# Will this change to a Trainium2 kernel pass its check?

The kernel runs 3 model parts in a row (lintf, moonenc, read2) on the 8 cores of one Trainium2 chip. It is written with Tile and Bass and kept as a source tree under src/, which a build step joins into one file. The check builds it, runs it in the instruction-level simulator with the race detector on, and compares the outputs with a reference. The source before the change passes.

## The change

~~~diff
--- a/src/lintf/loads.py
+++ b/src/lintf/loads.py
@@ -3,8 +3,9 @@
 from src.lintf import config as C
 def _col(c, ins, name, at, n):
     return c.raw[:, at : at + n], ins[name].rearrange("(p j) -> p j", p=P)
-def first(L, c, ins):
-    x = ins["x"]
+def loads(L, c, ins, pid):
+    x, own = ins["x"], ins["x"].rearrange("(i s r) c -> s i r c", s=8, r=16)[bass.ds(pid, 1)]
+    wo = ins["w_o"].rearrange("(r p) c -> p r c", p=P)
     by_dim = "(p j) c -> p j c"
     out = {f"l.x{i}": (L.x[:, i, :], x[i * P : (i + 1) * P, :]) for i in range(C.TILES)}
     for n, w in (("q", L.wq), ("k", L.wk), ("v", L.wv)):
@@ -16,12 +17,7 @@
         "l.b_k": _col(c, ins, "b_k", C.B_QK + 1, 1),
         "l.b_v": (c.bv[:], ins["b_v"][:].partition_broadcast(P)),
     }
-    return out
-def rest(L, c, ins, pid):
-    own = ins["x"].rearrange("(i s r) c -> s i r c", s=8, r=16)[bass.ds(pid, 1)]
-    wo = ins["w_o"].rearrange("(r p) c -> p r c", p=P)
-    by_dim = "(p j) c -> p j c"
-    return {
+    return out | {
         "l.xo": (L.xo[:], own.rearrange("s i r c -> (s i) r c")),
         "l.b_o": (c.rows[C.ROW_O : C.ROW_O + 1, :], ins["b_o"][None, :]),
         "l.wo0": (L.wo[:, :4, :], wo[:, :4, :]),
--- a/src/lintf/program.py
+++ b/src/lintf/program.py
@@ -1,6 +1,7 @@
 from src.common import banks, exchange, warm
 from src.common.names import AF
 from src.lintf import merge, mix, mlp, norm1, project
+from src.moonenc import program as moonenc
 from src.moonenc.project import tables
 from src.read2 import fill
 from src.read2.config import WINDOWS
@@ -47,6 +48,7 @@
     merge.normed(K)
     merge.turned(K)
     merge.spread(K)
+    moonenc.prepare(K)
     K.act.preload_act_table(AF.Gelu_apprx_tanh)
     spin(5, 14)
     mlp.up(K, 0)
--- a/src/moonenc/attend.py
+++ b/src/moonenc/attend.py
@@ -10,11 +10,11 @@
         mm.turn(pe, K.c.ident, [(out[:, i * P : (i + 1) * P], x[:, 3 * n + i, 52:104]) for i in range(3)]).then_inc(T.peB, 1)
     mm.turn(pe, K.c.ident, [(q[:, i * P : (i + 1) * P], x[:, i, 0:52]) for i in range(6)]).then_inc(T.peB, 1)
     dve.wait_ge(T.peB, l * C.PE_B + 1)
-    dve.tensor_copy(M.kT[:, :384], k0[:, :384]).then_inc(T.dvB, 1)
+    dve.tensor_copy(M.kT[:52, :384], k0[:, :384]).then_inc(T.dvB, 1)
     act.wait_ge(T.peB, l * C.PE_B + 2)
-    act.activation(M.kT[:, 384:], k1[:, :384], AF.Copy).then_inc(T.acB, 1)
+    act.activation(M.kT[:52, 384:], k1[:, :384], AF.Copy).then_inc(T.acB, 1)
     dve.wait_ge(T.peB, l * C.PE_B + 3)
-    dve.tensor_copy(M.qT[:], q[:, :768]).then_inc(T.dvB, 1)
+    dve.tensor_copy(M.qT[:52], q[:, :768]).then_inc(T.dvB, 1)
 def moved(l, i):
     on_act = sum(t <= i for t in C.ON_ACT)
     return l * len(C.ON_ACT) + on_act, l * (6 - len(C.ON_ACT)) + i + 1 - on_act
@@ -94,7 +94,6 @@
         out_of_psum(K, l, i)
         if i:
             values(K, l, i - 1)
-        spin(2)
     values(K, l, C.TILES - 1)
     divided(K, l)
     K.act.preload_act_table(AF.Gelu_apprx_tanh)
--- a/src/moonenc/plan.py
+++ b/src/moonenc/plan.py
@@ -19,8 +19,8 @@
         self.hT = z.put("hT", [KP, KB, OWN], BF)
         self.hM = z.put("hM", [KP + 1, KB, OWN], BF)
         self.qkv = z.put("qkv", [OWN, 8, 3, 52], BF)
-        self.qT = z.put("qT", [52, 768], BF)
-        self.kT = z.put("kT", [52, 768], BF)
+        self.qT = z.put("qT", [P, 768], BF)
+        self.kT = z.put("kT", [P, 768], BF)
         self.tmp = z.put("tmp", [OWN, 4, 2, 8, 16], F32)
         z.at -= 4096
         self.pr = z.put("pr", [P, 2, 768], BF)
--- a/src/moonenc/program.py
+++ b/src/moonenc/program.py
@@ -5,14 +5,19 @@
 from src.moonenc import config as C
 from src.read2 import fill
 from src.read2.config import WINDOWS
+def prepare(K):
+    K.pool.memset(K.m.hM[96:, 3, :], 1.0).then_inc(K.mm.vec, 1)
+    for n, t in enumerate((K.m.qT, K.m.kT)):
+        K.pool.wait_ge(K.mm.vec, 4 + n)
+        K.pool.memset(t[:], 0.0).then_inc(K.mm.vec, 1)
 def run(K):
     M, T = K.m, K.mm
     def spin(bank, count):
         warm.spin(K.pe, K.c.ident, banks.bank(K.pairs, bank), count)
     K.pool.wait_ge(K.lm.sent, 16 * 9)
-    K.pool.memset(M.hM[96:, 3, :], 1.0).then_inc(T.vec, 1)
+    K.pool.sem_inc(T.vec, 1)
     for e in (K.pe, K.act, K.dve):
-        e.wait_ge(T.vec, 4)
+        e.wait_ge(T.vec, 7)
     fill.wait_all(K, K.pe, WINDOWS[0].stop)
     for l in range(2):
         K.dve.wait_ge(K.lm.y if l == 0 else T.dvC, 1 if l == 0 else C.DV_C)
--- a/src/order.py
+++ b/src/order.py
@@ -1,12 +1,13 @@
 EARLY = ("l.g_a", "l.b_a", "l.b_q", "l.b_k")
-FIRST = ("l.x0", "l.x1", "l.x2", "l.x3", "l.x4", "l.x5", "l.wq", "l.wk", "l.wv", "l.b_v")
+OWN = ("l.xo", "m.cos", "m.sin")
 REST = (
-    "l.xo", "l.b_o", "l.wo0", "l.wo1", "l.g_m", "l.b_m", "l.b_mup", "l.wu", "l.wd", "l.b_mdown",
-    "m.g_a0", "m.g_m0", "m.g_a1", "m.g_m1", "m.cos", "m.sin", "m.b_dn", "m.wq0", "m.wk0", "m.wv0", "m.wo0",
-    ("lm", "land_mix", 16), "m.up0", "m.b_up0", ("lm", "land_h2", 16), "m.dn0", "r.tab0", ("lm", "land_p0", 16), "r.tab1",
+    "l.x0", "l.x1", "l.x2", "l.x3", "l.x4", "l.x5", "l.wq", "l.wk", "l.wv", "l.b_v",
+    "l.b_o", "l.wo0", "l.wo1", "l.g_m", "l.b_m", "l.b_mup", "l.wu", "l.wd", "l.b_mdown",
+    "m.g_a0", "m.g_m0", "m.g_a1", "m.g_m1", "m.b_dn", "m.wq0", "m.wk0", "m.wv0", "m.wo0",
+    ("lm", "land_mix", 16), "m.up0", "m.b_up0", ("lm", "land_h2", 16), "m.dn0", "r.tab0", "r.tab1",
     ("lm", "land_p3", 16), "r.tab2", ("mm", "land_qkv0", 16), "r.tab3", "m.wq1", "m.wk1", "m.wv1",
-    ("mm", "land_mix0", 16), "r.tab4", "r.tab5", ("mm", "peC", 2), "m.wo1", ("mm", "peC", 7), "m.up1", "m.b_up1", ("mm", "peC", 8), "m.dn1",
-    ("mm", "land_qkv1", 16), "r.gate", "r.up", "r.wd", "r.g_m", "r.g_out",
+    ("mm", "land_mix0", 16), "r.tab4", ("mm", "peC", 2), "m.wo1", ("mm", "peC", 7), "m.up1", "m.b_up1", ("mm", "peC", 8), "m.dn1",
+    ("mm", "land_qkv1", 16), "r.tab5", "r.gate", "r.up", "r.wd", "r.g_m", "r.g_out",
 )
-N = {name: n for n, name in enumerate(EARLY + FIRST + tuple(x for x in REST if isinstance(x, str)))}
+N = {name: n for n, name in enumerate(EARLY + OWN + tuple(x for x in REST if isinstance(x, str)))}
 
--- a/src/schedule.py
+++ b/src/schedule.py
@@ -28,14 +28,12 @@
     K.ins = {n: {k[len(n) + 1 :]: v for k, v in ins.items() if k.startswith(n + "_")} for n in ("lintf", "moonenc", "read2")}
     return K
 def weights(K):
-    loads = lintf_loads.first(K.l, K.c, K.ins["lintf"])
-    stream.run(K.act, K, order.EARLY, order.N, loads)
-    stream.run(K.sp, K, order.FIRST, order.N, loads)
-    pid = K.sp.partition_id()
-    loads |= lintf_loads.rest(K.l, K.c, K.ins["lintf"], pid)
+    pid = K.act.partition_id()
+    loads = lintf_loads.loads(K.l, K.c, K.ins["lintf"], pid)
     loads |= moonenc_loads.loads(K.m, K.c, K.ins["moonenc"], pid)
     loads |= read2_loads.loads(K.r, K.ins["read2"])
-    stream.run(K.sp, K, order.REST, order.N, loads)
+    for queue, names in ((K.act, order.EARLY + order.OWN), (K.sp, order.REST)):
+        stream.run(queue, K, names, order.N, loads)
 def spread_results(K, y0, y1):
     K.pool.wait_ge(K.rm.land_h2, 16)
     exchange.gather(K.pool, y0[:, :, :], K.l.y[:], K.rm.land_y0, K.rm.sent, "R p f -> S R p f")
~~~

## Review

The change moves loads between queues, adds prepare with memsets of hM, qT and kT, and raises a wait on vec from 4 to 7. This look opens the moonenc plan: where do qT, kT and hM lie in the arena, and which tiles overlap them?

~~~text
$ cat -n src/moonenc/plan.py | sed -n '1,45p'
1	from src.common.arena import Zone
2	from src.common.names import BF, F32, P
3	from src.moonenc.config import D, HB, HID, KB, KP, OWN, PAD
4	class Plan:
5	    def __init__(self, nc, y):
6	        z = Zone(nc, "turnw", "m")
7	        self.w = {n: z.put("w" + n, [KP, KB, D + PAD], BF) for n in "qkvo"}
8	        self.up = z.put("up", [KP + 1, KB, HID + PAD], BF)
9	        self.dn = z.put("dn", [P, HB, D + PAD], BF)
10	        self.qkvA, self.mixA = [], []
11	        for l, (zone, at) in enumerate((("wo", 12288), ("hid", 0))):
12	            z = Zone(nc, zone, "m")
13	            self.qkvA.append(z.put(f"qkvA{l}", [P, 6, 156], BF, at=at))
14	            self.mixA.append(z.put(f"mixA{l}", [OWN, 8, 52], BF))
15	        z = Zone(nc, "keep", "m", span=21696)
16	        self.x0 = y[:, :D]
17	        self.x = z.put("x", [OWN, D], F32)
18	        self.xh = z.put("xh", [OWN, D], BF)
19	        self.hT = z.put("hT", [KP, KB, OWN], BF)
20	        self.hM = z.put("hM", [KP + 1, KB, OWN], BF)
21	        self.qkv = z.put("qkv", [OWN, 8, 3, 52], BF)
22	        self.qT = z.put("qT", [52, 768], BF)
23	        self.kT = z.put("kT", [52, 768], BF)
24	        self.tmp = z.put("tmp", [OWN, 4, 2, 8, 16], F32)
25	        z.at -= 4096
26	        self.pr = z.put("pr", [P, 2, 768], BF)
27	        self.pT = z.put("pT", [P, 2, 6, P], BF)
28	        self.mix = z.put("mix", [P, 6, 52], BF)
29	        self.mT = z.put("mT", [KP, KB, OWN], BF)
30	        self.hid = z.put("hid", [P, HB, OWN], BF)
31	        self.y = z.put("y", [OWN, D], BF)
32	        self.st = z.put("st", [OWN, 1, 6], F32)
33	        self.mv = z.put("mv", [OWN, 2], F32)
34	        self.rstd = z.put("rstd", [OWN, 1], F32)
35	        self.nm = z.put("nm", [P, 6], F32)
36	        self.rs = z.put("rs", [P, 6], F32)
37	NAMES = ("peA", "acA", "dvA", "poA", "peB", "acB", "dvB", "sc", "mx", "ex", "tn", "evd", "eva", "va", "peC", "acC", "dvC", "poC", "vec", "sent")
38	class Marks:
39	    def __init__(self, tc):
40	        for n in NAMES:
41	            setattr(self, n, tc.alloc_semaphore("m_" + n))
42	        self.land_qkv = [tc.alloc_semaphore(f"m_land_qkv{l}", fresh=True) for l in range(2)]
43	        self.land_qkv0, self.land_qkv1 = self.land_qkv
44	        self.land_mix = [tc.alloc_semaphore(f"m_land_mix{l}", fresh=True) for l in range(2)]
45	        self.land_mix0, self.land_mix1 = self.land_mix
~~~

The file src/schedule.py is where the change rewires the weight loads. This look opens it: how are plans placed, and in what order do the engines run their parts?

~~~text
$ cat -n src/schedule.py | sed -n '1,78p'
1	from types import SimpleNamespace
2	from src import order
3	from src.common import banks, exchange, stream
4	from src.common.consts import Consts
5	from src.common.names import BF
6	from src.lintf import loads as lintf_loads
7	from src.lintf import program as lintf
8	from src.lintf.plan import Marks as LintfMarks
9	from src.lintf.plan import Plan as LintfPlan
10	from src.moonenc import loads as moonenc_loads
11	from src.moonenc import program as moonenc
12	from src.moonenc.plan import Marks as MoonencMarks
13	from src.moonenc.plan import Plan as MoonencPlan
14	from src.read2 import fill
15	from src.read2 import loads as read2_loads
16	from src.read2 import program as read2
17	from src.read2.config import FILL
18	from src.read2.plan import Marks as Read2Marks
19	from src.read2.plan import Plan as Read2Plan
20	def setup(tc, ins):
21	    nc = tc.nc
22	    K = SimpleNamespace(tc=tc, nc=nc, pe=nc.tensor, act=nc.scalar, dve=nc.vector, pool=nc.gpsimd, sp=nc.sync)
23	    K.pairs, K.ring, K.c = banks.place(nc), stream.ring(tc), Consts(nc)
24	    K.made, K.end, K.end2, K.gone, K.gone2 = (tc.alloc_semaphore(n) for n in ("made", "end", "end2", "gone", "gone2"))
25	    K.l, K.lm = LintfPlan(nc), LintfMarks(tc)
26	    K.m, K.mm = MoonencPlan(nc, K.l.y), MoonencMarks(tc)
27	    K.r, K.rm = Read2Plan(nc, K.m.y), Read2Marks(tc)
28	    K.ins = {n: {k[len(n) + 1 :]: v for k, v in ins.items() if k.startswith(n + "_")} for n in ("lintf", "moonenc", "read2")}
29	    return K
30	def weights(K):
31	    loads = lintf_loads.first(K.l, K.c, K.ins["lintf"])
32	    stream.run(K.act, K, order.EARLY, order.N, loads)
33	    stream.run(K.sp, K, order.FIRST, order.N, loads)
34	    pid = K.sp.partition_id()
35	    loads |= lintf_loads.rest(K.l, K.c, K.ins["lintf"], pid)
36	    loads |= moonenc_loads.loads(K.m, K.c, K.ins["moonenc"], pid)
37	    loads |= read2_loads.loads(K.r, K.ins["read2"])
38	    stream.run(K.sp, K, order.REST, order.N, loads)
39	def spread_results(K, y0, y1):
40	    K.pool.wait_ge(K.rm.land_h2, 16)
41	    exchange.gather(K.pool, y0[:, :, :], K.l.y[:], K.rm.land_y0, K.rm.sent, "R p f -> S R p f")
42	    exchange.gather(K.pool, y1[:, :, :], K.m.y[:], K.rm.land_y1, K.rm.sent, "R p f -> S R p f")
43	    K.sp.wait_ge(K.rm.land_y0, 16)
44	    K.sp.wait_ge(K.rm.land_y1, 16)
45	    K.sp.sem_inc(K.gone, 1)
46	def placed(K):
47	    own = [getattr(K.r, n) for n in K.r.READOUT]
48	    found = []
49	    for plan in (K.c, K.l, K.m, K.r):
50	        for v in vars(plan).values():
51	            found += v if isinstance(v, list) else list(v.values()) if isinstance(v, dict) else [v]
52	    found = [t for t in found if hasattr(t, "alloc_name") and all(t is not o for o in own)]
53	    both = [K.c.ident, K.r.h2A, K.r.tab, K.r.tabT, K.r.tab4, *K.pairs]
54	    return [t[:] for t in found + K.pairs], [t[:] for t in own + both if t is not K.r.finA]
55	def run(tc, ins, outs):
56	    K = setup(tc, ins)
57	    nc = tc.nc
58	    y = [nc.dram_tensor(f"y{n}_all", [8, 96, width], BF) for n, width in ((0, 1024), (1, 416))]
59	    layers, readout_only = placed(K)
60	    with tc.tile_critical(name="layers", done={(K.end, 1): layers, (K.gone, 1): [t[:, :, :] for t in y]}):
61	        weights(K)
62	        lintf.run(K)
63	        moonenc.run(K)
64	        read2.enter(K)
65	        spread_results(K, *y)
66	        fill.wait_all(K, K.pool, len(FILL))
67	        K.pool.sem_inc(K.end, 1)
68	    for n in range(2):
69	        nc.sync.dma_start(outs[n].rearrange("(i s r) c -> s i r c", s=8, r=16), y[n][:, :, :].rearrange("s (i r) c -> s i r c", r=16))
70	    tc.no_sync_barrier()
71	    with tc.tile_critical(name="readout", done={(K.end2, 1): readout_only, (K.gone2, 1): [K.r.finA[:]]}):
72	        read2.leave(K)
73	        K.sp.wait_ge(K.rm.land_fin, 16)
74	        K.sp.sem_inc(K.gone2, 1)
75	        for mark, sends in ((K.lm.sent, 11), (K.mm.sent, 4), (K.rm.sent, 8)):
76	            K.pool.wait_ge(mark, 16 * sends)
77	        K.pool.sem_inc(K.end2, 1)
78	    nc.sync.dma_start(outs[2][:, :], K.r.finA[:])
~~~

Nothing of src/lintf/plan.py, which src/schedule.py imports, has been printed. This look opens it: at which offsets do the lintf tiles lie, and does any share bytes with the moonenc arena?

~~~text
$ cat -n src/lintf/plan.py | sed -n '1,50p'
1	from src.common.arena import Zone
2	from src.common.names import BF, F32, P
3	class Plan:
4	    def __init__(self, nc):
5	        def zone(name):
6	            return Zone(nc, name, "l")
7	        self.x = zone("x").put("x", [P, 6, 1024], BF)
8	        self.xh = zone("hid").put("xh", [P, 3, 1024], BF)
9	        self.hT = zone("norm").put("hT", [P, 8, 768], BF)
10	        z = zone("qkv")
11	        self.wq, self.wk, self.wv = (z.put(n, [P, 8, P], BF) for n in ("wq", "wk", "wv"))
12	        self.wo = zone("wo").put("wo", [P, 8, 1024], BF)
13	        z = zone("mlp")
14	        self.wd = z.put("wd", [P, 4, 1024], BF)
15	        self.wu = z.put("wu", [P, 8, 512], BF)
16	        self.h2A = zone("x").put("h2A", [P, 3, 8, 2, 8, 16], BF)
17	        self.got = zone("norm").put("got", [P, 6, 1024], BF)
18	        self.hid = zone("hid").put("hid", [P, 4, 768], BF)
19	        self.part = zone("wo").put("part", [P, 6, 1024], BF)
20	        z = zone("keep")
21	        self.qT = z.put("qT", [P, 768], BF)
22	        self.kT = z.put("kT", [P, 768], BF)
23	        self.e = z.put("e", [P, 2, 384], F32)
24	        self.xh2 = z.put("xh2", [96, 1024], BF, at=3072)
25	        z.at = 6144
26	        self.ktok = z.put("ktok", [P, 5, P], BF)
27	        self.va = z.put("va", [P, 6, 2, 65], BF)
28	        self.A = z.put("A", [P, 2, 6, P], BF)
29	        self.state = z.put("state", [P, 5, 130], BF)
30	        self.mix = z.put("mix", [P, 6, P], BF)
31	        self.mixT = z.put("mixT", [P, 8, 6, 16], BF)
32	        self.mixA = z.put("mixA", [P, 8, 96], BF)
33	        self.xo = z.put("xo", [96, 1024], BF)
34	        self.h2 = z.put("h2", [P, 6, 8, 16], BF)
35	        z.at = 21696
36	        self.x2 = z.put("x2", [96, 1024], F32)
37	        self.y = z.put("y", [96, 1024], BF)
38	        self.st = z.put("st", [P, 2, 2, 6], F32)
39	        self.mv = z.put("mv", [P, 6, 2], F32)
40	        self.rstd = z.put("rstd", [P, 6], F32)
41	        self.nmr = z.put("nmr", [P, 3], F32)
42	        self.den = z.put("den", [P, 6, 2], F32)
43	NAMES = ("pe1", "ac1", "dv1", "po1", "pe2", "ac2", "dv2", "pe3", "ac3", "dv3", "po3", "up", "hid", "dn", "pd", "pa", "sm", "bp", "bd", "ba", "bs", "y", "ready", "sent")
44	LANDS = ("mix", "h0", "h1", "h2", "p0", "p1", "p2", "p3", "b0", "b1")
45	class Marks:
46	    def __init__(self, tc):
47	        for n in NAMES:
48	            setattr(self, n, tc.alloc_semaphore("l_" + n, fresh=n == "ready"))
49	        for n in LANDS:
50	            setattr(self, "land_" + n, tc.alloc_semaphore("l_land_" + n, fresh=True))
~~~

The plans show moonenc and lintf both placed in zone keep: lintf qT, kT, e, xh2, xo and h2 lie below byte 21696, and moonenc may use up to byte 21696, so hM, qT and kT overlap lintf tiles. The sizes rest on D, OWN, KP and KB, which were not printed. What values do these constants have?

~~~text
$ cat -n src/moonenc/config.py | sed -n '1,11p'
1	D, HEADS, E, TILES, OWN, EPS = 416, 8, 52, 6, 96, 1e-5
2	KB, KP, HB = 4, 104, 13
3	HID, PAD = 1664, 16
4	SCALE = 0.138675049
5	UP = (5, 5, 3)
6	ON_ACT = (1, 4)
7	GAIN = 38
8	ROW = 64
9	PE_A, AC_A, DV_A, PO_A = 5, 5, 12, 1
10	PE_B, AC_B, DV_B = 3, 1, 4
11	PE_C, AC_C, DV_C, PO_C = 8, 5, 9, 1
~~~

The moonenc constants are D 416, OWN 96, KB 4 and KP 104. Terms give keep offsets: hM 3264 to 4032, qT 6528 to 8064, kT 8064 to 9600; lintf ktok 6144 to 7424, va 7424 to 8984 and A from 8992 overlap qT and kT. Hazards: those memsets against lintf readers, vec counts, PE operands, load queues. In the change the memsets of prepare raise vec to 4, 5 and 6, and the sem_inc in run makes it 7. Which lines of src/ increment vec or wait on it, or name sent of the lintf part?

~~~text
$ grep -rnE '\.vec\b|lm\.sent|"vec"' src
src/schedule.py:75:        for mark, sends in ((K.lm.sent, 11), (K.mm.sent, 4), (K.rm.sent, 8)):
src/moonenc/project.py:10:    pool.tensor_copy(c.cols[: C.KP, C.GAIN : C.GAIN + 16], c.raw[: C.KP, C.GAIN : C.GAIN + 16]).then_inc(M.vec, 1)
src/moonenc/project.py:11:    pool.tensor_scalar(c.turn[:, 0], c.turn_raw[:], C.SCALE, None, OP.mult).then_inc(M.vec, 1)
src/moonenc/project.py:12:    pool.tensor_copy(c.turn[:, 1], c.turn_raw[:]).then_inc(M.vec, 1)
src/moonenc/project.py:34:    dve.wait_ge(T.vec, 3)
src/moonenc/plan.py:37:NAMES = ("peA", "acA", "dvA", "poA", "peB", "acB", "dvB", "sc", "mx", "ex", "tn", "evd", "eva", "va", "peC", "acC", "dvC", "poC", "vec", "sent")
src/moonenc/program.py:12:    K.pool.wait_ge(K.lm.sent, 16 * 9)
src/moonenc/program.py:13:    K.pool.memset(M.hM[96:, 3, :], 1.0).then_inc(T.vec, 1)
src/moonenc/program.py:15:        e.wait_ge(T.vec, 4)
src/lintf/program.py:12:    exchange.credit(K.pool, K.lm.ready, K.lm.sent)
~~~

The increments of vec are three on pool at lines 10 to 12 of src/moonenc/project.py plus the memset of hM. In the change prepare follows merge.spread directly. What has pool waited on there, and which engines use xh2, xo and h2?

~~~text
$ cat -n src/lintf/merge.py | sed -n '1,74p'
1	from src.common import banks, exchange, mm, norm
2	from src.common.names import AF, OP
3	from src.common.stream import RING
4	from src.lintf import config as C
5	from src.order import N
6	def vectors(K):
7	    pool, c, M = K.pool, K.c, K.lm
8	    for n in ("g_m", "b_m", "b_mup"):
9	        pool.wait_ge(K.ring[N["l." + n] % RING], 16 * (N["l." + n] // RING + 1))
10	    pool.tensor_copy(c.cols[:, C.G_M : C.B_UP + 4], c.raw[:, C.G_M : C.B_UP + 4]).then_inc(M.po3, 1)
11	def residual(K):
12	    pe, L, c = K.pe, K.l, K.c
13	    pe.wait_ge(K.lm.ac2, 7)
14	    for n in ("xo", "b_o"):
15	        pe.wait_ge(K.ring[N["l." + n] % RING], 16 * (N["l." + n] // RING + 1))
16	    for n in range(2):
17	        at = slice(512 * n, 512 * n + 512)
18	        pairs = [(c.ident[:96, :96], L.xo[:, at]), (c.ones[0:1, :96], c.rows[C.ROW_O : C.ROW_O + 1, at])]
19	        mm.chain(pe, banks.bank(K.pairs, n)[:96, :], pairs, stop=False)
20	def sums(K):
21	    pe, L, M = K.pe, K.l, K.lm
22	    pe.wait_ge(M.land_mix, 16)
23	    for n in ("wo0", "wo1"):
24	        pe.wait_ge(K.ring[N["l." + n] % RING], 16 * (N["l." + n] // RING + 1))
25	    for n in range(2):
26	        at = slice(512 * n, 512 * n + 512)
27	        mm.chain(pe, banks.bank(K.pairs, n)[:96, :], [(L.mixA[:, r, :], L.wo[:, r, at]) for r in range(8)], start=False).then_inc(M.pe3, 1)
28	def normed(K):
29	    dve, act, pool, L, M = K.dve, K.act, K.pool, K.l, K.lm
30	    half = [banks.bank(K.pairs, n)[:96, :] for n in range(2)]
31	    st, mv, rstd, nmr = L.st[:96, 0], L.mv[:96, 0], L.rstd[:96, 0:1], L.nmr[:96, 0:1]
32	    for n in range(2):
33	        dve.wait_ge(M.pe3, 1 + n)
34	        last = norm.moments(dve, st[:, n : n + 1], half[n], 512)
35	    last.then_inc(M.dv3, 1)
36	    dve.wait_ge(M.dv3, 1)
37	    dve.bn_aggr(mv, st).then_inc(M.dv3, 1)
38	    dve.wait_ge(M.dv3, 2)
39	    dve.tensor_scalar(mv[:, 1:2], mv[:, 1:2], C.EPS, None, OP.add).then_inc(M.dv3, 1)
40	    pool.wait_ge(M.dv3, 3)
41	    norm.inverse(pool, rstd, mv[:, 1:2], K.c.half[:96]).then_inc(M.po3, 1)
42	    dve.wait_ge(M.po3, 2)
43	    norm.minus(dve, nmr, mv[:, 0:1], rstd).then_inc(M.dv3, 1)
44	    norm.center(dve, L.xh2[:, :512], half[0], mv[:, 0:1], rstd).then_inc(M.dv3, 1)
45	    act.wait_ge(M.dv3, 4)
46	    norm.center_act(act, L.xh2[:, 512:], half[1], nmr, rstd).then_inc(M.ac3, 1)
47	def turned(K):
48	    pe, act, dve, L, M, c = K.pe, K.act, K.dve, K.l, K.lm, K.c.cols
49	    pe.wait_ge(M.dv3, 5)
50	    pe.wait_ge(M.ac3, 1)
51	    x = L.xh2[:].rearrange("p (c j) -> p j c", j=8)
52	    for n, blocks in enumerate((range(5), range(5, 8))):
53	        out = banks.half(K.pairs, 2 + n)
54	        mm.turn(pe, K.c.ident, [(out[:, (j % 5) * 96 : (j % 5 + 1) * 96], x[:, j, :]) for j in blocks]).then_inc(M.pe3, 1)
55	    dve.wait_ge(M.pe3, 3)
56	    act.wait_ge(M.pe3, 4)
57	    for j in range(8):
58	        src = banks.half(K.pairs, 2 + j // 5)[:, (j % 5) * 96 : (j % 5 + 1) * 96].rearrange("p (i r) -> p i r", r=16)
59	        gain, bias = c[:, C.G_M + j : C.G_M + j + 1], c[:, C.B_M + j : C.B_M + j + 1]
60	        if j < 5:
61	            dve.tensor_scalar(L.h2[:, :, j, :], src, gain, bias, OP.mult, OP.add).then_inc(M.dv3, 1)
62	        else:
63	            act.activation(L.h2[:, :, j, :], src, AF.Identity, scale=gain, bias=bias).then_inc(M.ac3, 1)
64	    act.wait_ge(M.dv3, 5)
65	    for n in range(2):
66	        act.activation(L.x2[:, 512 * n : 512 * n + 512], banks.bank(K.pairs, n)[:96, :], AF.Copy).then_inc(M.ac3, 1)
67	def spread(K):
68	    pool, L, M = K.pool, K.l, K.lm
69	    pool.wait_ge(M.dv3, 10)
70	    pool.wait_ge(M.ac3, 4)
71	    for p, (i, n) in enumerate(C.PIECES):
72	        dst = L.h2A[:, p].rearrange("p s i j r -> p s (i j r)")
73	        src = L.h2[:, i : i + n].rearrange("p i j r -> p (i j r)")
74	        exchange.gather(pool, dst, src, getattr(M, f"land_h{p}"), M.sent, "R p f -> S p R f")
~~~

At spread pool has waited dv3 10 and ac3 4, and PE passed land_mix 16 before the sums whose results pool needs. The memsets of qT and kT overwrite ktok, va and A bytes. Which engines read ktok, va and A, and do those reads precede pe3 in engine order?

~~~text
$ cat -n src/lintf/mix.py | sed -n '1,80p'
1	from src.common import banks, exchange, mm
2	from src.common.names import AF, OP, P
3	from src.lintf import config as C
4	def scores(K, spin):
5	    pe, L, M = K.pe, K.l, K.lm
6	    pe.wait_ge(M.dv1, 33)
7	    for b, tiles in ((0, range(4)), (2, range(4, 6))):
8	        for i in tiles:
9	            tok = slice(i * P, (i + 1) * P)
10	            at = (i - tiles[0]) * P
11	            for h in range(2):
12	                rows = slice(64 * h, 64 * h + 64)
13	                out = banks.bank(K.pairs, b + h)[:, at : at + P]
14	                m = pe.matmul(out, L.kT[rows, tok], L.qT[rows, tok], start=True, stop=True, skip_group_check=True)
15	                if i == tiles[-1]:
16	                    m.then_inc(M.pe2, 1)
17	    out = banks.half(K.pairs, 4)
18	    mm.turn(pe, K.c.ident, [(out[:, c * P : (c + 1) * P], L.kT[:, c * P : (c + 1) * P]) for c in range(5)]).then_inc(M.pe2, 1)
19	    spin(3)
20	def masked(K):
21	    dve, L, M = K.dve, K.l, K.lm
22	    for n, (h, first, tiles) in enumerate(((0, 0, 4), (1, 0, 4), (0, 4, 2), (1, 4, 2))):
23	        dve.wait_ge(M.pe2, n + 1)
24	        src = banks.bank(K.pairs, n)[:, : tiles * P].rearrange("p (i t) -> p i t", t=P)
25	        mask = K.c.mask[:].unsqueeze(1).to_broadcast([P, tiles, P])
26	        dve.tensor_tensor(L.A[:, h, first : first + tiles, :], src, mask, OP.mult).then_inc(M.dv2, 1)
27	def states(K):
28	    pe, act, L, M = K.pe, K.act, K.l, K.lm
29	    act.wait_ge(M.pe2, 5)
30	    act.activation(L.ktok[:].rearrange("p c e -> p (c e)"), banks.half(K.pairs, 4)[:, : 5 * P], AF.Copy).then_inc(M.ac2, 1)
31	    pe.wait_ge(M.ac2, 1)
32	    pe.wait_ge(M.dv1, 34)
33	    for n, (bank, slots) in enumerate(((5, range(3)), (6, range(3, 5)))):
34	        for s in slots:
35	            out = banks.bank(K.pairs, bank)[:, (s - slots[0]) * 130 : (s - slots[0] + 1) * 130]
36	            last = mm.chain(pe, out, [(L.ktok[:, c, :], L.va[:, c].rearrange("p h e -> p (h e)")) for c in range(s + 1)])
37	        last.then_inc(M.pe2, 1)
38	        act.wait_ge(M.pe2, 6 + n)
39	        src = banks.bank(K.pairs, bank)[:, : len(slots) * 130].rearrange("p (s e) -> p s e", e=130)
40	        for h in range(2):
41	            rows, cols = slice(64 * h, 64 * h + 64), slice(65 * h, 65 * h + 65)
42	            act.activation(L.state[rows, slots[0] : slots[-1] + 1, cols], src[rows, :, cols], AF.Copy).then_inc(M.ac2, 1)
43	def outputs(K, spin):
44	    pe, L, M = K.pe, K.l, K.lm
45	    for g in range(2):
46	        pe.wait_ge(M.dv2, 2 + 2 * g)
47	        for i in range(3 * g, 3 * g + 3):
48	            tok = slice(i * P, (i + 1) * P)
49	            out = banks.bank(K.pairs, 7 if g == 0 else 4)[:, (i % 3) * 130 : (i % 3 + 1) * 130]
50	            if i in (1, 4):
51	                pe.wait_ge(M.ac2, 3 if i == 1 else 5)
52	            for h in range(2):
53	                last = mm.chain(pe, out[:, 65 * h : 65 * h + 65], [(L.A[:, h, i, :], L.va[:, i, h, :])], start=h == 0, stop=i == 0)
54	            if i:
55	                last = mm.chain(pe, out, [(L.qT[:, tok], L.state[:, i - 1, :])], start=False)
56	        last.then_inc(M.pe2, 1)
57	    spin(2)
58	def divided(K):
59	    dve, L, M = K.dve, K.l, K.lm
60	    for g in range(2):
61	        dve.wait_ge(M.pe2, 8 + g)
62	        tiles = slice(3 * g, 3 * g + 3)
63	        out = banks.bank(K.pairs, 7 if g == 0 else 4)[:, :390].rearrange("p (i h e) -> p i h e", i=3, h=2)
64	        den = L.den[:, tiles, :]
65	        dve.tensor_scalar(den, out[:, :, :, 64], 1e-6, None, OP.add).then_inc(M.dv2, 1)
66	        dve.wait_ge(M.dv2, 5 + 3 * g)
67	        dve.reciprocal(den, den).then_inc(M.dv2, 1)
68	        dve.wait_ge(M.dv2, 6 + 3 * g)
69	        mix = L.mix[:, tiles, :].rearrange("p i (h e) -> p i h e", h=2)
70	        dve.tensor_tensor(mix, out[:, :, :, 0:64], den.unsqueeze(3).to_broadcast([P, 3, 2, 64]), OP.mult).then_inc(M.dv2, 1)
71	def turned(K, spin):
72	    pe, act, pool, L, M = K.pe, K.act, K.pool, K.l, K.lm
73	    for g in range(2):
74	        pe.wait_ge(M.dv2, 7 + 3 * g)
75	        out = banks.half(K.pairs, g)
76	        mm.turn(pe, K.c.ident, [(out[:, n * P : (n + 1) * P], L.mix[:, 3 * g + n, :]) for n in range(3)]).then_inc(M.pe2, 1)
77	        spin(2)
78	        act.wait_ge(M.pe2, 10 + g)
79	        dst = L.mixT[:, :, 3 * g : 3 * g + 3, :].rearrange("p s i r -> p i s r")
80	        act.activation(dst, out[:, : 3 * P].rearrange("p (i s r) -> p i s r", i=3, r=16), AF.Copy).then_inc(M.ac2, 1)
~~~

PE is the reader of ktok, va and A in the printed lines 33 to 56 of src/lintf/mix.py, earlier in PE order than the pe3 increments. In src/moonenc/attend.py, which operands do the score matmuls take from qT and kT?

~~~text
$ cat -n src/moonenc/attend.py | sed -n '1,80p'
1	from src.common import banks, exchange, mm, softmax, warm
2	from src.common.names import AF, OP, P
3	from src.moonenc import config as C
4	def heads(K, l):
5	    pe, act, dve, M, T = K.pe, K.act, K.dve, K.m, K.mm
6	    x = M.qkvA[l]
7	    pe.wait_ge(T.land_qkv[l], 16)
8	    k0, k1, q = (banks.half(K.pairs, n)[:52] for n in (4, 5, 6))
9	    for n, out in enumerate((k0, k1)):
10	        mm.turn(pe, K.c.ident, [(out[:, i * P : (i + 1) * P], x[:, 3 * n + i, 52:104]) for i in range(3)]).then_inc(T.peB, 1)
11	    mm.turn(pe, K.c.ident, [(q[:, i * P : (i + 1) * P], x[:, i, 0:52]) for i in range(6)]).then_inc(T.peB, 1)
12	    dve.wait_ge(T.peB, l * C.PE_B + 1)
13	    dve.tensor_copy(M.kT[:, :384], k0[:, :384]).then_inc(T.dvB, 1)
14	    act.wait_ge(T.peB, l * C.PE_B + 2)
15	    act.activation(M.kT[:, 384:], k1[:, :384], AF.Copy).then_inc(T.acB, 1)
16	    dve.wait_ge(T.peB, l * C.PE_B + 3)
17	    dve.tensor_copy(M.qT[:], q[:, :768]).then_inc(T.dvB, 1)
18	def moved(l, i):
19	    on_act = sum(t <= i for t in C.ON_ACT)
20	    return l * len(C.ON_ACT) + on_act, l * (6 - len(C.ON_ACT)) + i + 1 - on_act
21	def scores(K, l, i):
22	    pe, M, T = K.pe, K.m, K.mm
23	    if i == 0:
24	        pe.wait_ge(T.dvB, l * C.DV_B + 2)
25	        pe.wait_ge(T.acB, l * C.AC_B + 1)
26	    if i >= 2:
27	        pe.wait_ge(T.ex, 6 * l + i - 1)
28	    for n in range(2):
29	        out = K.pairs[i % 2][:, n, :384]
30	        last = pe.matmul(out, M.qT[:, i * P : (i + 1) * P], M.kT[:, n * 384 : (n + 1) * 384], start=True, stop=True)
31	    last.then_inc(T.sc, 1)
32	def row_max(K, l, i):
33	    K.dve.wait_ge(K.mm.sc, 6 * l + i + 1)
34	    softmax.minus_max(K.dve, K.m.nm[:, i : i + 1], K.pairs[i % 2][:, :, :384]).then_inc(K.mm.mx, 1)
35	def weights(K, l, i):
36	    act, M, T = K.act, K.m, K.mm
37	    act.wait_ge(T.mx, 6 * l + i + 1)
38	    if i >= 2:
39	        act.wait_ge(T.tn, 6 * l + i - 1)
40	    pr = M.pr[:, i % 2, :].rearrange("p (n k) -> p n k", n=2)
41	    softmax.exps(act, pr, K.pairs[i % 2][:, :, :384], M.nm[:, i : i + 1], M.rs[:, i : i + 1]).then_inc(T.ex, 1)
42	def turned(K, l, i):
43	    pe, T = K.pe, K.mm
44	    pe.wait_ge(T.ex, 6 * l + i + 1)
45	    if i >= 2:
46	        a, d = moved(l, i - 2)
47	        pe.wait_ge(T.eva, a)
48	        pe.wait_ge(T.evd, d)
49	    out = banks.half(K.pairs, 4 + i % 2)
50	    pr = K.m.pr[:, i % 2, :]
51	    mm.turn(pe, K.c.ident, [(out[:, t * P : (t + 1) * P], pr[:, t * P : (t + 1) * P]) for t in range(6)]).then_inc(T.tn, 1)
52	def out_of_psum(K, l, i):
53	    T, src, dst = K.mm, banks.half(K.pairs, 4 + i % 2)[:, :768], K.m.pT[:, i % 2].rearrange("p t q -> p (t q)")
54	    engine = K.act if i in C.ON_ACT else K.dve
55	    engine.wait_ge(T.tn, 6 * l + i + 1)
56	    if i >= 2:
57	        engine.wait_ge(T.va, 6 * l + i - 1)
58	    if i in C.ON_ACT:
59	        K.act.activation(dst, src, AF.Copy).then_inc(T.eva, 1)
60	    else:
61	        K.dve.tensor_copy(dst, src).then_inc(T.evd, 1)
62	def values(K, l, i):
63	    pe, M, T = K.pe, K.m, K.mm
64	    a, d = moved(l, i)
65	    pe.wait_ge(T.eva, a)
66	    pe.wait_ge(T.evd, d)
67	    out = banks.bank(K.pairs, 6)[:, i * 52 : (i + 1) * 52]
68	    mm.chain(pe, out, [(M.pT[:, i % 2, t, :], M.qkvA[l][:, t, 104:156]) for t in range(6)]).then_inc(T.va, 1)
69	def divided(K, l):
70	    dve, pool, M, T = K.dve, K.pool, K.m, K.mm
71	    dve.wait_ge(T.ex, 6 * l + 6)
72	    dve.reciprocal(M.rs[:], M.rs[:]).then_inc(T.dvB, 1)
73	    dve.wait_ge(T.va, 6 * l + 6)
74	    dve.wait_ge(T.dvB, l * C.DV_B + 3)
75	    out = banks.bank(K.pairs, 6)[:, :312].rearrange("p (i e) -> p i e", e=52)
76	    dve.tensor_tensor(M.mix[:], out, M.rs[:].unsqueeze(2).to_broadcast([P, 6, 52]), OP.mult).then_inc(T.dvB, 1)
77	    pool.wait_ge(T.dvB, l * C.DV_B + 4)
78	    exchange.scatter(pool, M.mixA[l][:], M.mix[:], T.land_mix[l], T.sent, "R (S r) i e -> S (i r) R e", r=16)
79	def run(K, l):
80	    def spin(count):
~~~

Scores multiply whole partition ranges of qT and kT on PE after dvB and acB waits. In the change PE reads the zeros there, while ACT and DVE only write their copies into qT and kT, which have to come after the memsets. In src/moonenc/program.py, does the wait on vec precede heads on each engine, and what follows?

~~~text
$ cat -n src/moonenc/program.py | sed -n '1,47p'
1	from src.common import banks, warm
2	from src.lintf import config as LC
3	from src.lintf import late
4	from src.moonenc import attend, mlp, normed, project
5	from src.moonenc import config as C
6	from src.read2 import fill
7	from src.read2.config import WINDOWS
8	def run(K):
9	    M, T = K.m, K.mm
10	    def spin(bank, count):
11	        warm.spin(K.pe, K.c.ident, banks.bank(K.pairs, bank), count)
12	    K.pool.wait_ge(K.lm.sent, 16 * 9)
13	    K.pool.memset(M.hM[96:, 3, :], 1.0).then_inc(T.vec, 1)
14	    for e in (K.pe, K.act, K.dve):
15	        e.wait_ge(T.vec, 4)
16	    fill.wait_all(K, K.pe, WINDOWS[0].stop)
17	    for l in range(2):
18	        K.dve.wait_ge(K.lm.y if l == 0 else T.dvC, 1 if l == 0 else C.DV_C)
19	        normed.rows(K, M.x0 if l == 0 else M.x[:], T.dvA, T.poA, l * C.PO_A, l * C.DV_A)
20	        if l == 0:
21	            late.window(K, LC.LATE_WINDOWS[0])
22	        else:
23	            fill.window(K, WINDOWS[3])
24	            spin(4, 5)
25	        normed.turned(K, M.hT, C.GAIN + 8 * l, 0, T.peA, T.acA, T.dvA, l * C.PE_A, l * C.AC_A, l * C.DV_A)
26	        spin(4, 2)
27	        project.sums(K, l)
28	        project.turn_by_position(K, l)
29	        if l == 0:
30	            late.window(K, LC.LATE_WINDOWS[1])
31	            late.send(K, 0)
32	            late.send(K, 1)
33	            late.wait_all(K, K.pe, 12)
34	        else:
35	            fill.window(K, WINDOWS[4])
36	            K.pe.wait_ge(T.dvA, C.DV_A + 10)
37	            late.total(K, 1)
38	            fill.wait_all(K, K.pe, WINDOWS[4].stop)
39	            K.pe.wait_ge(K.lm.y, 3)
40	        attend.run(K, l)
41	        fill.window(K, WINDOWS[1 if l == 0 else 5])
42	        spin(1, 3)
43	        second = WINDOWS[2 if l == 0 else 6]
44	        mlp.merge(K, l, lambda: (fill.window(K, second), spin(6, 4)))
45	        fill.wait_all(K, K.pe, second.stop)
46	        mlp.hidden(K, l)
47	        mlp.second(K, l)
~~~

The wait on vec stands before heads in src/moonenc/program.py. The order of loads is the other half of the change, and SP waits on the semaphores inside REST. In the change tab5 moves behind land_qkv1, while fill.window runs with WINDOWS[3] and WINDOWS[4] ahead of attend. Which table pieces does fill touch, and how does it wait for them?

~~~text
$ cat -n src/read2/fill.py | sed -n '1,38p'
1	from src.common import banks, gaps, mm
2	from src.common.names import AF, P
3	from src.common.stream import RING
4	from src.read2 import config as C
5	from src.order import N
6	def wait_all(K, engine, units):
7	    gaps.wait_all(engine, K.rm.fd, K.rm.fa, C.FILL, units)
8	def turns(K, units):
9	    pe, R = K.pe, K.r
10	    for u in units:
11	        g, b = (u // 4, u % 4) if u < 24 else (u - 24, 4)
12	        gaps.wait_bank(pe, K.rm.fd, K.rm.fa, C.FILL, u)
13	        load = N[f"r.tab{g}"]
14	        pe.wait_ge(K.ring[load % RING], 16 * (load // RING + 1))
15	        out = banks.half(K.pairs, C.FILL[u][0])
16	        if b < 4:
17	            pairs = [(out[:, t * P : (t + 1) * P], R.tab[:, g * C.TILES + t, b * P : (b + 1) * P]) for t in range(C.TILES)]
18	        else:
19	            pairs = [(out[64 * (t // 4) : 64 * (t // 4) + 64, (t % 4) * P : (t % 4 + 1) * P], R.tab[:, g * C.TILES + t, 512:]) for t in range(C.TILES)]
20	        mm.turn(pe, K.c.ident, pairs).then_inc(K.rm.fp, 1)
21	def out(K, units, engine):
22	    R = K.r
23	    for u in units:
24	        if C.FILL[u][1] != engine:
25	            continue
26	        g, b = (u // 4, u % 4) if u < 24 else (u - 24, 4)
27	        src = banks.half(K.pairs, C.FILL[u][0])
28	        dst, src = (R.tabT[:, C.SLOT[g], b, :], src) if b < 4 else (R.tab4[:, g, :], src[:, :512])
29	        if engine == "dve":
30	            K.dve.wait_ge(K.rm.fp, u + 1)
31	            K.dve.tensor_copy(dst, src).then_inc(K.rm.fd, 1)
32	        else:
33	            K.act.wait_ge(K.rm.fp, u + 1)
34	            K.act.activation(dst, src, AF.Copy).then_inc(K.rm.fa, 1)
35	def window(K, units):
36	    turns(K, units)
37	    out(K, units, "act")
38	    out(K, units, "dve")
~~~

The window calls were printed, but not the windows. In src/read2/config.py, which fill items make up WINDOWS and FILL, so that the piece of tab used in each window can be named?

~~~text
$ cat -n src/read2/config.py | sed -n '1,15p'
1	D, WIDE, EXTRA, HID, OWN, EPS = 576, 416, 160, 192, 16, 1e-6
2	KB, KP = 6, 96
3	GROUPS, TILES = 6, 8
4	HALF = 288
5	SLOT = (1, 2, 3, 0, 4, 5)
6	_WINDOWS = (
7	    ((5, "act"), (6, "dve"), (5, "act"), (6, "dve")),
8	    ((4, "act"), (5, "dve")), ((5, "act"), (7, "act")),
9	    ((5, "act"), (7, "act")), ((5, "act"), (7, "dve"), (6, "dve"), (5, "act"), (7, "dve"), (6, "dve")),
10	    ((7, "dve"), (4, "act"), (5, "dve")), ((5, "act"), (7, "act")),
11	    ((7, "dve"), (6, "act"), (7, "dve")), ((6, "act"), (7, "dve"), (6, "act"), (7, "dve")), ((6, "act"), (7, "dve")),
12	)
13	FILL = sum(_WINDOWS, ())
14	_ENDS = [sum(map(len, _WINDOWS[: n + 1])) for n in range(len(_WINDOWS))]
15	WINDOWS = [range(end - len(w), end) for w, end in zip(_WINDOWS, _ENDS)]
~~~

Counted by terms 4, 2, 2, 2, 6, 3, windows 0 to 5 hold 19 units, so unit 20, the first of tab5, lies in window 6, inside mlp.merge after attend waits land_qkv1. The memset of hM overlaps the tile e at partitions 96 to 104. Which engines use e and va, and before which counts, in src/lintf/project.py?

~~~text
$ cat -n src/lintf/project.py | sed -n '1,63p'
1	from src.common import banks
2	from src.common.names import AF, OP, P
3	from src.common.stream import RING
4	from src.lintf import config as C
5	from src.order import N
6	BANKS = ((4, 5, 6), (7, 4, 5))
7	def wait_block(K, g, j):
8	    if g == 0:
9	        K.pe.wait_ge(K.lm.ac1, 4 + j)
10	    elif j < 4:
11	        K.pe.wait_ge(K.lm.ac1, 16 + j)
12	    else:
13	        K.pe.wait_ge(K.lm.dv1, 21 + j)
14	def sums(K, g):
15	    pe, L, M = K.pe, K.l, K.lm
16	    q, k, v = (banks.bank(K.pairs, b)[:, : C.HALF] for b in BANKS[g])
17	    at = slice(g * C.HALF, (g + 1) * C.HALF)
18	    if g == 0:
19	        for n in ("wq", "wk", "wv"):
20	            pe.wait_ge(K.ring[N["l." + n] % RING], 16 * (N["l." + n] // RING + 1))
21	    steps = [(j, s) for j in range(C.KB) for s in "qkv"] if g == 0 else [(j, s) for s in "qkv" for j in range(C.KB)]
22	    for j, s in steps:
23	        start, stop = j == 0, j == C.KB - 1
24	        if g == 1 and start and s != "q":
25	            pe.wait_ge(M.dv1, 29 if s == "k" else 30)
26	        if s == "q":
27	            wait_block(K, g, j)
28	            last = pe.matmul(q, L.wq[:, j, :], L.hT[:, j, at], start=start, stop=stop)
29	        elif s == "k":
30	            last = pe.matmul(k, L.wk[:, j, :], L.hT[:, j, at], start=start, stop=stop)
31	        else:
32	            for i in range(3):
33	                tok = slice(g * C.HALF + i * P, g * C.HALF + (i + 1) * P)
34	                last = pe.matmul(v[:, i * P : (i + 1) * P], L.hT[:, j, tok], L.wv[:, j, :], start=start and i == 0, stop=stop, skip_group_check=True)
35	        if stop:
36	            last.then_inc(M.pe1, 1)
37	def elu_act(K, g):
38	    act, L, M, c = K.act, K.l, K.lm, K.c.cols
39	    act.wait_ge(M.po1, 6)
40	    for n in range(2):
41	        act.wait_ge(M.pe1, 4 + n if g == 0 else 10 + n)
42	        if g == 1:
43	            act.wait_ge(M.dv1, 29 + n)
44	        src = banks.bank(K.pairs, BANKS[g][n])[:, : C.HALF]
45	        act.activation(L.e[:, n, :], src, AF.Relu, scale=-1.0, bias=c[:, C.NEG_B + n : C.NEG_B + n + 1]).then_inc(M.ac1, 1)
46	    for n in range(2):
47	        act.wait_ge(M.ac1, 12 + 8 * g + n)
48	        act.activation(L.e[:, n, :], L.e[:, n, :], AF.Exp, scale=-1.0).then_inc(M.ac1, 1)
49	def elu_dve(K, g):
50	    dve, L, M, c = K.dve, K.l, K.lm, K.c
51	    at = slice(g * C.HALF, (g + 1) * C.HALF)
52	    for n, out in enumerate((L.qT, L.kT)):
53	        dve.wait_ge(M.ac1, 14 + 8 * g + n)
54	        src = banks.bank(K.pairs, BANKS[g][n])[:, : C.HALF]
55	        dve.scalar_tensor_tensor(out[:, at], src, c.cols[:, C.B_ONE + n : C.B_ONE + n + 1], L.e[:, n, :], OP.add, OP.max).then_inc(M.dv1, 1)
56	    dve.wait_ge(M.pe1, 6 if g == 0 else 12)
57	    if g == 0:
58	        dve.wait_ge(K.ring[N["l.b_v"] % RING], 16 * (N["l.b_v"] // RING + 1))
59	    src = banks.bank(K.pairs, BANKS[g][2])[:, : C.HALF].rearrange("p (i h e) -> p i h e", i=3, h=2)
60	    for h in range(2):
61	        bias = c.bv[:, 64 * h : 64 * h + 64].unsqueeze(1).to_broadcast([P, 3, 64])
62	        last = dve.tensor_tensor(L.va[:, 3 * g : 3 * g + 3, h, 0:64], src[:, :, h, :], bias, OP.add)
63	    last.then_inc(M.dv1, 1)
~~~

In src/lintf/project.py ACT and DVE use e, DVE writes va, and PE waits dv1 33 and 34 in mix before its reads, so these end before pe3. Among what stayed unread are lines 81 to 83 of src/lintf/mix.py, src/moonenc/normed.py and the limits of partition_id on ACT. Does the changed kernel pass the check?

## Verdict

1. The change moves own x, cos and sin to ACT, renumbers the loads, drops SP's wait on land_p0, puts tab5 behind land_qkv1, deletes a spin, and zeroes padded qT and kT in prepare, during lintf.
2. Memory, the heaviest risk: in keep, qT is 6528 to 8064 and kT 8064 to 9600, over lintf ktok, va and A (6144 to 12064). Before, the qT and kT writes came in attend and the hM memset after lm.sent 144. Now PE reads ktok, va and A (mix.py 33 to 56) before merge.sums increments pe3; DVE waits pe3 and pool waits dv3 10 and ac3 4 in spread, ahead of prepare. The hM memset hits e at partitions 96 to 104, whose ACT and DVE uses precede dv1 33; xh2 has 96 partitions.
3. vec: 3 from tables, 3 memsets and 1 sem_inc make 7; PE, ACT and DVE wait 7 before heads, so the zeros precede the copies. tmp starts at 9600, after kT.
4. Ring: consumers wait through N.
5. tab5: windows 0 to 5 hold 4+2+2+2+6+3 = 19 units, so unit 20 is in window 6, after PE passed land_qkv1: no cycle.
6. Still open: the ACT register for partition_id. Passing weighs most.

Forecast: passes.

## The check

~~~text
tile_stack_lintf_moonenc_read2.py: 40 modules, 1616 lines
Relative error of output 0 in the simulator: 3.094e-03
Relative error of output 1 in the simulator: 3.569e-03
Relative error of output 2 in the simulator: 8.937e-03
1 passed
~~~

## What the pass rests on

The changed kernel passed, with relative errors from 3.094e-03 to 8.937e-03. The order that carries most weight is prepare after merge.spread on pool, behind its waits on dv3 10 and ac3 4. Does the check fail when prepare follows tables instead, ahead of these waits?

The place of prepare after merge.spread guards the shared bytes of keep: pool has waited dv3 10 and ac3 4 there, which follow pe3 and so the PE reads of ktok, va and A. Placed just after tables, the memsets have no wait that orders them against the ACT and DVE uses of e, the DVE writes of va and A, the ACT write of ktok, or the PE reads of these tiles. The race detector should report a memset of prepare against such an access; the same misplacement would let PE read zeros in place of values.

~~~diff
--- a/src/lintf/program.py
+++ b/src/lintf/program.py
@@ -35,6 +35,7 @@
     project.elu_dve(K, 1)
     merge.vectors(K)
     tables(K)
+    moonenc.prepare(K)
     mix.scores(K, lambda count: spin(6, count))
     mix.masked(K)
     mix.states(K)
@@ -48,7 +49,6 @@
     merge.normed(K)
     merge.turned(K)
     merge.spread(K)
-    moonenc.prepare(K)
     K.act.preload_act_table(AF.Gelu_apprx_tanh)
     spin(5, 14)
     mlp.up(K, 0)
~~~

The build should succeed and the run should fail with a data race: likely a RaceCondition between a pool memset of prepare on hM, qT or kT and an access to lintf e, va, ktok or A that nothing orders with it.

~~~text
tile_stack_lintf_moonenc_read2.py: 40 modules, 1616 lines
E   concourse.bass_interp.WorkerRaceCondition: Worker process crashed during simulation: 1 (exit code 1), 2 (exit code 1), 3 (exit code 1), 4 (exit code 1), 5 (exit code 1), 6 (exit code 1), 7 (exit code 1), 8 (exit code 1)
E   Worker 1 raised bass_rust.RaceCondition: Serialization hazard (Pool instruction with Q7 core 6 writing SBUF partitions 96-111 then Pool instruction with Q7 core 0 writing SBUF partitions 96-111): the earlier instruction is Pool instruction #25 and engine Pool is only synchronized with Pool instructions through #22 when the current instruction issues; two Q7 cores both reading, or both writing, the same 16 SBUF partitions at the same time can corrupt data and hang the Pool engine (seen on trn2 hardware). Make the Pool engine wait for the earlier instruction's completion before it issues the current one.
E   Earlier instruction:
E   I-664 :  PL TensorCopy wait:S[load6]>=16 out=[dt.float32@timed_kernel/c_cols_100_set+38:[[64, 104], [1, 16]]] in=[dt.bfloat16@timed_kernel/c_raw_99_set+38:[[64, 104], [1, 16]]]  update:S[m_vec]++1 layer=timed_kernel
E   Current instruction:
E   I-667 :  PL Memset out=[dt.bfloat16@timed_kernel/m_hM_151_set+37152:[[384, 9], [1, 96]]] mode=Const constant=16256  update:S[m_vec]++1 layer=timed_kernel
E   (The other workers' errors are in this exception's `raised`, and on stderr.)
1 failed
~~~

## Why

In the changed src/lintf/program.py pool runs tables, normed and spread ahead of prepare. After the table copies pool issues norm.inverse, which raises po3 to 2; DVE waits po3 2 before it raises dv3 to 10, and spread makes pool wait dv3 10 ahead of the hM memset. The try bears this out: with prepare directly after tables, the run ended in a RaceCondition, a serialization hazard on partitions 96-111 between the TensorCopy into cols (#25) and the hM memset, Pool being synchronized only through #22. The try slipped in expecting lintf e, va, ktok or A as the other side; no run isolates that overlap, nor which later wait suffices. In these runs, the hM memset failed directly behind the table copies and held, before the change and in it, with spread's wait on dv3 10 between them.

Read before the verdict: src/moonenc/plan.py:1-45, src/schedule.py:1-78, src/lintf/plan.py:1-50, src/moonenc/config.py:1-11, src/lintf/merge.py:1-74, src/lintf/mix.py:1-80, src/moonenc/attend.py:1-80, src/moonenc/program.py:1-47, src/read2/fill.py:1-38, src/read2/config.py:1-15, src/lintf/project.py:1-63.
